# Will this change to a Trainium2 kernel pass its check?

The kernel runs 4 model parts in a row (eva02, gmlpl, whispd, pythia410) on the 8 cores of one Trainium2 chip. It is written with Tile and Bass and kept as a source tree under src/, which a build step joins into one file. The check builds it, runs it in the instruction-level simulator with the race detector on, and compares the outputs with a reference. The source before the change passes.

## The change

~~~diff
--- a/src/common/pipeline.py
+++ b/src/common/pipeline.py
@@ -22,4 +22,17 @@
                 nc.vector.wait_ge(self.products, 2 * u + 2)
                 nc.vector.wait_ge(self.first, u + 1)
                 join().then_inc(self.joined, 1)
+    def feed(self, name, steps, finished):
+        nc, done = self.kit.nc, {(self.joined, len(steps)): []}
+        for tile, count in finished:
+            done.setdefault((self.products, count), []).append(tile)
+        with self.kit.tc.tile_critical(name=name, done=done):
+            for make, _ in steps:
+                make().then_inc(self.joined, 1)
+            for i, (_, groups) in enumerate(steps):
+                nc.tensor.wait_ge(self.joined, i + 1)
+                for group in groups:
+                    for out, lhsT, rhs, start, stop in group:
+                        ins = nc.tensor.matmul(out, lhsT, rhs, start=start, stop=stop)
+                    ins.then_inc(self.products, 1)
 
--- a/src/eva02/down.py
+++ b/src/eva02/down.py
@@ -1,26 +1,31 @@
 from src.common import norm
 from src.common.dims import ALU, CORES, FP32
 from src.common.interleave import Work
-from src.common.matmul import chain
 from src.eva02.config import D, EPS, HID, HP, HT, OWN
 HALVES = (slice(0, 512), slice(512, D))
 def run(kit, bank, gram_bank):
-    nc = kit.nc
-    w = [kit.buf(f"eva02.wdown#{i}") for i in range(6)]
+    nc, last = kit.nc, HT - 1
+    w, raws, hgs = ([kit.buf(f"eva02.{n}#{i}") for i in range(k)] for n, k in (("wdown", 2 * HT), ("hidall", HT), ("hg", HT)))
     x1, y = kit.buf("eva02.x1"), kit.buf("eva02.y")
     gains = kit.vecs["eva02.g_hid.16"].rearrange("p (r t) -> p r t", t=HT)
     ps, gram = [kit.arena.bank(bank + i, [OWN, 512], FP32, "down") for i in range(2)], kit.arena.bank(gram_bank, [OWN, OWN + 1], FP32, "gram")
+    def make(t):
+        wide = gains[:, :, t].unsqueeze(2).to_broadcast([HP, CORES, OWN])
+        return lambda: nc.vector.tensor_tensor(out=hgs[t][:], in0=raws[t][:, :, :OWN], in1=wide, op=ALU.mult)
+    def product(t, r, i):
+        return ps[i][:], hgs[t][:, r, :], w[2 * t + r // 4][:, r % 4, HALVES[i]], t == 0 and r == 0, t == last and r == CORES - 1
+    steps = []
     for t in range(HT):
-        raw, hg, last = kit.buf(f"eva02.hidall#{t}"), kit.buf(f"eva02.hg#{t}"), t == HT - 1
-        nc.vector.tensor_tensor(out=hg[:], in0=raw[:, :, :OWN], in1=gains[:, :, t].unsqueeze(2).to_broadcast([HP, CORES, OWN]), op=ALU.mult)
-        kit.gate("e.down", chain(kit, gram[:], ((raw[:, r, :OWN], raw[:, r, :]) for r in range(CORES)), start=t == 0, stop=last))
-        if last:
-            mv = statistics(kit, gram, OWN)
-            pre(kit, x1, mv)
-        order = [(i, r) for i in range(2) for r in range(CORES)] if last else [(i, r) for r in range(CORES) for i in range(2)]
-        for i, r in order:
-            nc.tensor.matmul(ps[i][:], hg[:, r, :], w[2 * t + r // 4][:, r % 4, HALVES[i]], start=t == 0 and r == 0, stop=last and r == CORES - 1)
-        yield Work(4.6)
+        squares = [(gram[:], raws[t][:, r, :OWN], raws[t][:, r, :], t == 0 and r == 0, t == last and r == CORES - 1) for r in range(CORES)]
+        both = [product(t, r, i) for r in range(CORES) for i in range(2)]
+        halves = [[product(t, r, i) for r in range(CORES)] for i in range(2)]
+        steps.append((make(t), [squares, *(halves if t == last else [both])]))
+    groups = sum(len(g) for _, g in steps)
+    finished = [(gram, groups - 2), (ps[0], groups - 1), *((tile, groups) for tile in (ps[1], *w, *raws, *hgs))]
+    kit.pipe.feed("eva02_down", steps, finished)
+    yield Work(14.0)
+    mv = statistics(kit, gram, OWN)
+    pre(kit, x1, mv)
     for i, at in enumerate(HALVES):
         nc.vector.scalar_tensor_tensor(out=y[:, at], in0=ps[i][:], scalar=mv[:, 1:2], in1=x1[:, at], op0=ALU.mult, op1=ALU.add)
 def statistics(kit, gram, own):
--- a/src/eva02/terms.py
+++ b/src/eva02/terms.py
@@ -25,7 +25,7 @@
         pick = kit.consts.ident[0:2, i : i + 1].to_broadcast([2, ROWS])
         for at in HALVES:
             ps = kit.arena.bank(spread_bank, [ROWS, 512], FP32, "spread")
-            kit.nc.tensor.matmul(ps[:], pick, sums[0][:, at], start=True, stop=False)
+            kit.gate("e.terms", kit.nc.tensor.matmul(ps[:], pick, sums[0][:, at], start=True, stop=False))
             kit.nc.tensor.matmul(ps[:], pick, sums[1][:, at], start=False, stop=i == 0)
             if i == 1:
                 kit.nc.tensor.matmul(ps[:], kit.consts.ones[0:1, :ROWS], kit.vecs["eva02.b_down"][0:1, at], start=False, stop=True)
--- a/src/schedule.py
+++ b/src/schedule.py
@@ -113,7 +113,8 @@
     fill.chain(e_terms.spread(kit, 7))
     fill.add("source", w_prep.source(kit, 6))
     enter(kit, "e.down")
-    fill.chain(e_down.run(kit, 0, 2), lambda: pump("gmlpl.wu", gates["e.down"]))
+    pump("gmlpl.wu", gates["e.terms"])
+    fill.chain(e_down.run(kit, 0, 2))
 def gmlpl(kit, fill, pump, gates):
     gb, gc = g_config.PARTS
     enter(kit, "g.in")
@@ -145,6 +146,7 @@
     others = [g_out.send(kit, o, 6) for o in g_config.OTHERS], [g_out.add(kit, o, 6 + i % 2) for i, o in enumerate(g_config.OTHERS)]
     fill.add("gmlp", g_inproj.gate_half(kit, gc, Banks(kit.arena, 6, 2)), g_gate.run(kit, gc, 6, 3.0, False), *others[0], g_out.wait(4.0), *others[1])
     fill.chain(w_self.run(kit))
+    kit.nc.sync.dma_start(out=kit.outs[1][1:192:2, :], in_=kit.buf("whispd.x")[:])
     pump("whispd.wco2", gates["w.heads.q"])
     fill.finish("source", "keys")
     enter(kit, "w.cross")
@@ -168,13 +170,12 @@
     for o in g_config.OTHERS:
         kit.wires.gather(y1[at : at + o.rows], kit.buf(f"gmlpl.sum.{o.name}")[:], "R p f -> S p R f")
         at += o.rows
-    enter(kit, "p.out")
-    fill.chain(p_out.run(kit))
     at = 0
     for o in g_config.OTHERS:
         row, step = o.part.t0 + o.first, o.step
         dst = kit.outs[1][row : row + step * (o.rows - 1) + 1 : step, :]
         kit.nc.sync.dma_start(out=dst, in_=y1[at : at + o.rows].rearrange("p r f -> p (r f)"))
         at += o.rows
-    kit.nc.sync.dma_start(out=kit.outs[1][1:192:2, :], in_=kit.buf("whispd.x")[:])
+    enter(kit, "p.out")
+    fill.chain(p_out.run(kit))
 
~~~

## Review

The change moves the eva02 down products into a new critical section named eva02_down, opened by the new method feed, and moves output copies in schedule.py. The first question is what the existing pipeline class does with its semaphores products, first and joined, and who increments them.

~~~text
$ cat -n src/common/pipeline.py | sed -n '1,60p'
1	TURNS = 3
2	class Pipeline:
3	    def __init__(self, kit):
4	        self.kit = kit
5	        self.products, self.first, self.joined = (kit.tc.alloc_semaphore("pipe_" + n) for n in ("products", "first", "joined"))
6	    def run(self, name, units, finished):
7	        nc, done = self.kit.nc, {}
8	        for tile, count in finished:
9	            done.setdefault((self.joined, count), []).append(tile)
10	        done |= {(self.products, 2 * len(units)): [], (self.first, len(units)): []}
11	        with self.kit.tc.tile_critical(name=name, done=done):
12	            for u, (pair, act, join) in enumerate(units):
13	                if u >= TURNS:
14	                    nc.tensor.wait_ge(self.joined, u - TURNS + 1)
15	                    nc.scalar.wait_ge(self.joined, u - TURNS + 1)
16	                for chain in pair:
17	                    for i, (out, lhsT, rhs) in enumerate(chain):
18	                        ins = nc.tensor.matmul(out, lhsT, rhs, start=i == 0, stop=i == len(chain) - 1)
19	                    ins.then_inc(self.products, 1)
20	                nc.scalar.wait_ge(self.products, 2 * u + 1)
21	                act().then_inc(self.first, 1)
22	                nc.vector.wait_ge(self.products, 2 * u + 2)
23	                nc.vector.wait_ge(self.first, u + 1)
24	                join().then_inc(self.joined, 1)
~~~

Pipeline.run counts from zero on three semaphores allocated once, at line 5 of src/common/pipeline.py, and these lines show no clear between uses. The question is where docs/ explains tile_critical with done.

~~~text
$ grep -rnE 'tile_critical|done=|done map' docs
(library or docs, not printed)
~~~

The section on critical sections begins at line 116 of docs/trainium-docs/programming-models/02-tile.md, and its line 147 says, of done, that values count from the section's entry. The question is what rule the page gives for values in done, for tiles listed or left out, and for waits in the body.

~~~text
$ cat -n docs/trainium-docs/programming-models/02-tile.md | sed -n '114,172p'
(library or docs, not printed)
~~~

Lines 147 to 168 of docs/trainium-docs/programming-models/02-tile.md say that counts start at the section's entry, that a body must add exactly its largest listed value on each path, and that the drains stay when a tensor written in the context, or placed with alloc_sbuf_tensor_at, is missing from done. The question is what src/schedule.py traces in the eva02 part up to the down stage, and in what order.

~~~text
$ cat -n src/schedule.py | sed -n '36,115p'
36	from src.whispd import mlp as w_mlp
37	from src.whispd import plan as w_plan
38	from src.whispd import prep as w_prep
39	from src.whispd import self_attn as w_self
40	STAGES = (
41	    "boot", "e.qkv", "e.attend", "e.mix", "e.mlp", "e.down", "g.in", "g.gate", "g.out",
42	    "w.self", "w.cross", "w.mlp", "p.attend", "p.out", "end",
43	)
44	def run(tc, ins, outs):
45	    landing = e_plan.landing() + g_plan.landing() + w_plan.landing() + p_plan.landing()
46	    bufs = consts.plan("boot", "end") + Rows.plan() + BLOCKS.plan() + landing + e_plan.bufs() + g_plan.bufs() + w_plan.bufs() + p_plan.bufs()
47	    with ExitStack() as stack:
48	        plan = stack.enter_context(arena.opened(tc, bufs, STAGES))
49	        small = stack.enter_context(tc.tile_pool(name="small", bufs=6))
50	        kit = Kit(tc, ins, outs, plan, small, pid=tc.nc.partition_id(), fill=Fillers())
51	        kit.stream, kit.pipe = Stream(kit), Pipeline(kit)
52	        kit.fill.idle = lambda us: warm.idle(kit, us)
53	        y0 = tc.nc.dram_tensor("y0_all", [CORES, 80, e_config.D], BF16)
54	        y1 = tc.nc.dram_tensor("y1_all", [416, CORES, g_config.SLICE], BF16)
55	        kit.mem = tc.nc.dram_tensor("mem_all", [CORES, 128, 6, 192], BF16)
56	        dsts = [kit.buf(b.name)[:] for b in landing] + [y0[:, :, :], y1[:, :, :], kit.mem[:, :, :, :]]
57	        kit.wires = stack.enter_context(exchange.opened(tc, dsts, 48))
58	        stack.enter_context(tc.manual_schedule())
59	        begin(kit)
60	        layers(kit, y0, y1)
61	def enter(kit, stage):
62	    kit.arena.now = stage
63	def begin(kit):
64	    kit.consts = consts.Consts(kit)
65	    kit.consts.warm(kit)
66	    warm.idle(kit, 4.5)
67	    e_load.first(kit)
68	    w_load.memory(kit)
69	    kit.nc.gpsimd.memset(kit.buf("vec.rows")[:], 0.0)
70	    kit.stream.now(kit.nc.sync, ["vec.rows"], BLOCKS.moves(kit))
71	    e_load.owned(kit)
72	    for load in (e_load.stream, p_load.keys, w_load.source, g_load.stream, w_load.stream, p_load.stream):
73	        load(kit)
74	def vectors(kit):
75	    sp, load = kit.nc.sync, kit.stream.now
76	    load(sp, ["rows"], [*e_plan.ROWS.moves(kit), *g_plan.ROWS.moves(kit), *w_plan.HEAD_ROWS.moves(kit), *w_plan.ROWS.moves(kit), *p_plan.ROWS.moves(kit)])
77	    load(sp, ["gmlpl.cols"], g_plan.COLS.moves(kit))
78	    load(sp, ["whispd.cols"], w_plan.COLS.moves(kit))
79	    load(sp, ["pythia410.cols"], p_plan.COLS.moves(kit))
80	    load(sp, ["pythia410.angle"], p_load.angles(kit))
81	def layers(kit, y0, y1):
82	    fill, pump, gates = kit.fill, kit.stream.pump, kit.gates
83	    eva02(kit, fill, pump, gates)
84	    gmlpl(kit, fill, pump, gates)
85	    whispd(kit, fill, pump, gates, y0)
86	    pythia410(kit, fill, y1)
87	def eva02(kit, fill, pump, gates):
88	    kit.ropes = Ring(kit.arena, "eva02.rope", 4)
89	    enter(kit, "e.qkv")
90	    pump("eva02.wup")
91	    vectors(kit)
92	    pump("eva02.wdown#3")
93	    fill.chain(e_qkv.run(kit))
94	    e_boot.blanks(kit)
95	    e_plan.COLS.widen(kit)
96	    fill.add("q", e_qkv.rest_of_q(kit))
97	    fill.add("turn", w_prep.turn_memory(kit, 6))
98	    fill.finish("q", "turn")
99	    enter(kit, "e.attend")
100	    BLOCKS.turn(kit, 7)
101	    fill.chain(e_attend.run(kit))
102	    enter(kit, "e.mix")
103	    g_prep.lower(kit)
104	    fill.chain(e_mix.run(kit, 0, 2, lambda: warm.idle(kit, 3.5)))
105	    fill.chain(e_terms.make(kit, 6))
106	    fill.chain(g_prep.turn(kit, Banks(kit.arena, 6, 2)))
107	    warm.idle(kit, 2.0, 5)
108	    enter(kit, "e.mlp")
109	    g_prep.picks(kit)
110	    fill.chain(w_prep.causal(kit, 6))
111	    fill.chain(e_mlp.run(kit, 0), lambda: pump("pythia410.kraw", gates["e.mlp"]))
112	    w_prep.send_memory(kit)
113	    fill.chain(e_terms.spread(kit, 7))
114	    fill.add("source", w_prep.source(kit, 6))
115	    enter(kit, "e.down")
~~~

The hazards to follow are: gmlpl.wu and the loads before it landing in memory still in use, section counts, drains on tiles left out of done, and whispd.x changing later. src/schedule.py runs e_mlp at line 111, before the down stage. The question is how the tiles that the new section reads are produced in src/eva02/mlp.py, and which tiles the earlier section lists.

~~~text
$ cat -n src/eva02/mlp.py | sed -n '1,50p'
1	from src.common.dims import ACT, ALU, FP32
2	from src.common.interleave import Work
3	from src.common.pipeline import TURNS
4	from src.eva02.config import CH, HP, HT, OWN
5	N = 4 * OWN
6	WEIGHTS = ("gate", "up")
7	def run(kit, bank):
8	    h2, w = [kit.buf(f"eva02.h2all{i}") for i in range(2)], [kit.buf("eva02.w" + a) for a in WEIGHTS]
9	    probe = kit.arena.bank(bank + 6, [128, OWN], FP32, "probe")
10	    kit.gate("e.mlp", kit.nc.tensor.matmul(probe[:], kit.consts.ones[:], h2[1][:, 7, 3, :], start=True, stop=True))
11	    hids, sgs = [kit.buf(f"eva02.hid#{t}") for t in range(HT)], [kit.buf(f"eva02.sg#{i}") for i in range(TURNS)]
12	    banks = [kit.arena.bank(bank + i, [HP, N], FP32, WEIGHTS[i % 2]) for i in range(2 * TURNS)]
13	    order = [(t, g) for t in range(HT) for g in range(2)]
14	    units = [unit(kit, u, t, g, h2, w, banks, sgs, hids[t]) for u, (t, g) in enumerate(order)]
15	    finished = [(hids[t], 2 * t + 2) for t in range(HT)] + [(tile, len(order)) for tile in (*h2, *w, *banks, *sgs)]
16	    kit.pipe.run("eva02_mlp", units, finished)
17	    yield Work(15.7)
18	    for t in range(HT):
19	        kit.wires.scatter(kit.buf(f"eva02.hidall#{t}")[:, :, :OWN], hids[t][:], "R p (S j) -> S p R j", j=OWN)
20	def unit(kit, u, t, g, h2, w, banks, sgs, hid):
21	    gate, up = banks[2 * (u % TURNS)], banks[2 * (u % TURNS) + 1]
22	    sg, cols, cores, here = sgs[u % TURNS], slice(HP * t, HP * t + HP), slice(4 * g, 4 * g + 4), slice(N * g, N * g + N)
23	    def products(i, ps):
24	        out = ps[:].rearrange("p (r j) -> p r j", j=OWN)
25	        return [(out, w[i][:, c, cols], h2[c // 4][:, cores, c % 4, :]) for c in range(CH)]
26	    def act():
27	        return kit.nc.scalar.activation(sg[:], gate[:], ACT.Silu, bias=kit.vecs["eva02.b_gate"][:, t : t + 1])
28	    def join():
29	        bias = kit.vecs["eva02.b_up"][:, t : t + 1]
30	        return kit.nc.vector.scalar_tensor_tensor(out=hid[:, here], in0=up[:], scalar=bias, in1=sg[:], op0=ALU.add, op1=ALU.mult)
31	    return (products(0, gate), products(1, up)), act, join
~~~

The lifetimes of hg, hidall and wdown decide whether the tiles taken together at the head of the section share bytes. The question is what src/eva02/plan.py lists for them.

~~~text
$ cat -n src/eva02/plan.py | sed -n '1,65p'
1	from src.common.arena import Buf, ring_bufs
2	from src.common.dims import BF16, CORES, FP32, P
3	from src.common.vectors import Columns, Rows, as_row, by_partition, plain
4	from src.eva02.config import CH, D, HCH, HP, HT, KT, N, OWN
5	FIRST = Columns("eva02.first", [(n, f"eva02_{n}", 128, CH, by_partition(CH)) for n in ("g_a", "b_a")], "boot", "e.qkv")
6	COLS = Columns("eva02", [(n, f"eva02_{n}", 128, CH, by_partition(CH)) for n in ("g_m", "b_m")], "boot", "e.mix")
7	ROWS = Rows("eva02", 0, [(n, "eva02_" + n, D, as_row) for n in ("b_down", "b_o")])
8	BLOCKS = [(f"eva02.{n}", f"eva02_{n}", HT, HP, plain) for n in ("b_gate", "b_up")] + [(f"eva02.{n}", f"eva02_{n}", HCH, HP, plain) for n in ("g_hid", "b_hid")]
9	def bufs():
10	    one = [
11	        ("cs", (P, KT, 64), BF16, "boot", "e.qkv"),
12	        ("csT", (64, N), BF16, "boot", "e.qkv"),
13	        *((f"w{n}", (P, CH, P), BF16, "boot", "e.qkv") for n in "qkv"),
14	        ("wf", (P, CH, 3, P), BF16, "boot", "e.qkv"),
15	        ("hT", (P, CH, N), BF16, "e.qkv", "e.qkv"),
16	        ("cosT", (P, N), BF16, "boot", "e.qkv"),
17	        ("sinT", (P, N), BF16, "boot", "e.qkv"),
18	        ("bqkv", (1, 3, P), BF16, "boot", "e.qkv"),
19	        ("biases", (1, 3, P), BF16, "boot", "e.qkv"),
20	        ("qT", (P, N), BF16, "e.qkv", "e.attend"),
21	        ("kT", (P, N), BF16, "e.qkv", "e.attend"),
22	        ("v", (P, KT, P), BF16, "e.qkv", "e.attend"),
23	        ("wo", (P, CORES, D), BF16, "e.qkv", "e.mix"),
24	        *((f"w{n}", (P, CH, HT * HP), BF16, "e.qkv", "e.mlp") for n in ("gate", "up")),
25	        *((f"wdown#{k}", (HP, 4, D), BF16, "e.qkv", "e.down") for k in range(2 * HT)),
26	        ("wslice", (HP, HCH, P), BF16, "e.qkv", "e.mix"),
27	        ("own12", (2, P), FP32, "e.mix", "e.mlp"),
28	        ("two12", (2, 2, P), BF16, "e.mix", "e.mlp"),
29	        ("s1", (OWN, D), FP32, "e.mix", "e.down"),
30	        ("s2", (OWN, D), FP32, "e.mix", "e.down"),
31	    ]
32	    out = [Buf("eva02." + n, *rest) for n, *rest in one]
33	    out += [Buf(f"eva02.x#{i}", (P, D), BF16, "boot", "e.qkv") for i in range(KT)]
34	    out += ring_bufs("eva02.n", 2, (P, D), BF16, "e.qkv", "e.qkv")
35	    out += ring_bufs("eva02.rope", 4, (P, 320), BF16, "e.qkv", "e.qkv")
36	    out += ring_bufs("eva02.p", 3, (P, N), BF16, "e.attend", "e.attend")
37	    out += ring_bufs("eva02.pT", 3, (P, KT, P), BF16, "e.attend", "e.attend")
38	    mine = [
39	        ("xo", (OWN, D), BF16, "boot", "e.mix"),
40	        ("mixT", (P, N), BF16, "e.attend", "e.mix"),
41	        ("x1", (OWN, D), FP32, "e.mix", "e.down"),
42	        ("n2", (OWN, D), BF16, "e.mix", "e.mix"),
43	        ("h2T", (P, CH, OWN), BF16, "e.mix", "e.mlp"),
44	        ("y", (OWN, D), BF16, "e.down", "p.attend"),
45	    ]
46	    out += [Buf("eva02." + a, *rest) for a, *rest in mine]
47	    out += ring_bufs("eva02.sg", 3, (HP, 320), BF16, "e.mlp", "e.mlp")
48	    out += ring_bufs("eva02.hid", HT, (HP, N), BF16, "e.mlp", "e.down")
49	    out += ring_bufs("eva02.hg", HT, (HP, CORES, OWN), BF16, "e.down", "e.down")
50	    return out + FIRST.plan() + COLS.plan()
51	def landing():
52	    out = [Buf("eva02.all12", (2, 2, CORES, P), BF16, "boot", "e.down")]
53	    out += [Buf("eva02.mixall", (P, CORES, OWN), BF16, "boot", "e.mix")]
54	    out += [Buf(f"eva02.h2all{i}", (P, CORES, CH // 2, OWN), BF16, "boot", "e.mlp") for i in range(2)]
55	    return out + [Buf(f"eva02.hidall#{t}", (HP, CORES, OWN + 1), BF16, "boot", "e.down") for t in range(HT)]
~~~

The gain columns are read in the section through kit.vecs and are not in its finished list. The question is in which memory src/common/vectors.py keeps them and who writes it.

~~~text
$ cat -n src/common/vectors.py | sed -n '24,100p'
24	            kit.nc.gpsimd.tensor_copy(wide[:rows, at : at + n], raw[:rows, at : at + n])
25	            kit.vecs[f"{self.layer}.{name}"] = wide[:rows, at : at + n]
26	class Rows:
27	    WIDTH = 3200
28	    def __init__(self, layer, quarter, entries, start=0):
29	        self.layer, self.row, self.entries, self.at = layer, 32 * quarter, entries, {}
30	        width = start
31	        for name, _, n, _ in entries:
32	            self.at[name] = (width, n)
33	            width += n
34	        assert width <= self.WIDTH
35	    @classmethod
36	    def plan(cls):
37	        return [Buf("rows", (97, cls.WIDTH), BF16, "boot", "p.out")]
38	    def moves(self, kit):
39	        tile = kit.buf("rows")
40	        for name, key, n, how in self.entries:
41	            at, _ = self.at[name]
42	            kit.vecs[f"{self.layer}.{name}"] = tile[self.row : self.row + 1, at : at + n]
43	            yield tile[self.row : self.row + 1, at : at + n], how(kit, kit.ins[key])
44	    def ones(self, kit, n):
45	        return kit.consts.ones[self.row : self.row + 1, :n]
46	class Blocks:
47	    def __init__(self, entries):
48	        self.entries, self.at, self.n = entries, {}, 0
49	        for name, _, blocks, rows, _ in entries:
50	            self.at[name] = (self.n, blocks, rows)
51	            self.n += blocks
52	        assert self.n <= 128
53	    def plan(self):
54	        return [
55	            Buf("vec.rows", (self.n, 128), BF16, "boot", "e.attend"),
56	            Buf("vec.cols16", (128, self.n), BF16, "e.attend", "e.down"),
57	            Buf("vec.cols", (128, self.n), FP32, "e.attend", "p.out"),
58	        ]
59	    def moves(self, kit):
60	        tile = kit.buf("vec.rows")
61	        for name, key, blocks, rows, how in self.entries:
62	            at, _, _ = self.at[name]
63	            yield tile[at : at + blocks, :rows], how(kit, kit.ins[key]).rearrange("(k p) -> k p", p=rows)
64	    def turn(self, kit, bank):
65	        ps = kit.arena.bank(bank, [128, self.n], BF16, "vec")
66	        narrow, wide = kit.buf("vec.cols16"), kit.buf("vec.cols")
67	        kit.nc.tensor.transpose(ps[:], kit.buf("vec.rows")[:], kit.consts.ident[: self.n, : self.n])
68	        kit.nc.vector.tensor_copy(wide[:], ps[:])
69	        kit.nc.vector.tensor_copy(narrow[:], ps[:])
70	        for name, (at, blocks, rows) in self.at.items():
71	            kit.vecs[name] = wide[:rows, at : at + blocks]
72	            kit.vecs[name + ".16"] = narrow[:rows, at : at + blocks]
73	def by_partition(n):
74	    return lambda kit, ap: ap.rearrange("(p c) -> p c", c=n)
75	def plain(kit, ap):
76	    return ap
77	def as_row(kit, ap):
78	    return ap.rearrange("(o n) -> o n", o=1)
~~~

src/eva02/plan.py ends h2T, two12, own12 and the gate weights at e.mlp, and hg lives in e.down; vec.cols16 ends at e.down and is left out of done, as vec.cols is in src/eva02/mlp.py lines 15 and 27. A new hazard: loads under an earlier gate may overwrite the source of a send in flight. The question is how src/common/exchange.py tracks a send's source.

~~~text
$ cat -n src/common/exchange.py | sed -n '1,30p'
1	from contextlib import contextmanager
2	from src.common.dims import GROUP
3	class Wires:
4	    def __init__(self, cc):
5	        self.cc, self.left = cc, list(cc.sems)
6	    def _send(self, dst, src, **how):
7	        sem = self.left.pop(0)
8	        inc = self.cc.remote_dma_broadcast_einops(dst, src, remote_sem=sem, **how)
9	        self.cc.wait_inc(sem, inc, acquire=[dst])
10	    def gather(self, dst, src, pattern):
11	        self._send(dst, src, repeat=pattern)
12	    def scatter(self, dst, src, pattern, **sizes):
13	        self._send(dst, src, rearrange=pattern, sizes=sizes or None)
14	@contextmanager
15	def opened(tc, dsts, sends):
16	    with tc.collective(replica_groups=GROUP, shared_outs=dsts, sems=sends) as cc:
17	        yield Wires(cc)
~~~

src/common/exchange.py lines 8 and 9 pass remote_sem and acquire and no local_sem. The question is which lines of src/ call the wires, use h2T or two12, and add loads.

~~~text
$ grep -rnE 'wires\.|h2T|two12|own12|stream\.add|whole\(|def whole|pipe\.run' src
src/gmlpl/inproj.py:15:    kit.wires.gather(kit.buf("gmlpl.land")[:], hT[:].rearrange("p c j -> p (c j)"), "R p f -> S p R f")
src/gmlpl/inproj.py:33:    kit.wires.gather(kit.buf(f"gmlpl.statall.{x}")[:], stats[:].rearrange("p i k -> p (i k)"), "R p f -> S p R f")
src/gmlpl/load.py:4:    def whole(name, src):
src/gmlpl/load.py:5:        kit.stream.add("gmlpl." + name, lambda: [(kit.buf("gmlpl." + name)[:], src)])
src/gmlpl/load.py:9:        whole(name, w[:, :, bass.ds(kit.pid * CHANNELS + at, CHANNELS)])
src/gmlpl/load.py:10:    whole("wout", ins["gmlpl_w_out0"].rearrange("(m p) n -> p m n", p=128))
src/schedule.py:139:    kit.wires.gather(kit.buf("whispd.x")[:].rearrange("p (r f) -> p r f", f=g_config.SLICE), kit.buf("gmlpl.sum.odd")[:], "R p f -> S p R f")
src/schedule.py:151:    fill.chain(w_cross.run(kit, lambda: kit.wires.gather(y0[:, :, :], kit.buf("eva02.y")[:], "R p f -> S R p f")))
src/schedule.py:169:        kit.wires.gather(y1[at : at + o.rows], kit.buf(f"gmlpl.sum.{o.name}")[:], "R p f -> S p R f")
src/common/reduce.py:3:    kit.wires.scatter(every, part, "R p (S f) -> S p R f", f=width)
src/whispd/cross_attn.py:35:    kit.wires.gather(kit.buf("whispd.cmixall")[:], mixT[:, 1, :], "R p f -> S p R f")
src/whispd/mlp.py:29:    kit.wires.gather(kit.buf("whispd.y")[:, :D].rearrange("p (r f) -> p r f", f=SLICE), total[:], "R p f -> S p R f")
src/whispd/self_attn.py:37:    kit.wires.gather(kit.buf("whispd.mixall")[:], mixT[:, 0, :], "R p f -> S p R f")
src/whispd/load.py:8:        kit.stream.add("whispd.w" + n, lambda n=n, src=src: [(kit.buf("whispd.w" + n)[:], src)])
src/whispd/load.py:12:    def whole(name, src):
src/whispd/load.py:13:        kit.stream.add("whispd." + name, lambda: [(kit.buf("whispd." + name)[:], src)])
src/whispd/load.py:18:        whole(n, src[0:128])
src/whispd/load.py:19:        whole(n + "2", src[128:192])
src/whispd/load.py:20:    whole("wup", ins["whispd_w_up"].rearrange("(p c) n -> p c n", c=CH))
src/whispd/load.py:21:    whole("wdown", ins["whispd_w_down"].rearrange("(t p) n -> p t n", p=128))
src/whispd/prep.py:18:    kit.wires.gather(kit.mem[:, :, :, :], kit.buf("whispd.memT")[:], "R p c m -> S R p c m")
src/pythia410/load.py:9:    kit.stream.add("pythia410.kraw", lambda: cache(kit, "k"))
src/pythia410/load.py:11:    add, ins = kit.stream.add, kit.ins
src/pythia410/load.py:15:    def whole(name, src):
src/pythia410/load.py:19:    whole("wup", ins["pythia410_w_up"].rearrange("(p c) n -> p c n", c=CH))
src/pythia410/load.py:20:    whole("wo", ins["pythia410_w_o"][:, :])
src/pythia410/load.py:21:    whole("wdown", ins["pythia410_w_down"].rearrange("(t p) n -> p t n", p=128))
src/pythia410/out.py:33:    kit.wires.gather(yall[:], total[:], "R p f -> S p R f")
src/eva02/mix.py:11:    mixall, wo, xo, x1, n2, h2T = (kit.buf("eva02." + n) for n in ("mixall", "wo", "xo", "x1", "n2", "h2T"))
src/eva02/mix.py:26:    norm.feature_major(kit, Banks(kit.arena, turn_bank, 2), n2[:], OWN, CH, lambda c: h2T[:, c, :], kit.vecs["eva02.g_m"], kit.vecs["eva02.b_m"])
src/eva02/mix.py:28:        kit.wires.gather(kit.buf(f"eva02.h2all{i}")[:], h2T[:, 4 * i : 4 * i + 4, :], "R p c j -> S p R c j")
src/eva02/mlp.py:16:    kit.pipe.run("eva02_mlp", units, finished)
src/eva02/mlp.py:19:        kit.wires.scatter(kit.buf(f"eva02.hidall#{t}")[:, :, :OWN], hids[t][:], "R p (S j) -> S p R j", j=OWN)
src/eva02/terms.py:10:    own, two, every = (kit.buf("eva02." + n) for n in ("own12", "two12", "all12"))
src/eva02/terms.py:19:    kit.wires.gather(every[:], two[:], "R p i f -> S p i R f")
src/eva02/plan.py:27:        ("own12", (2, P), FP32, "e.mix", "e.mlp"),
src/eva02/plan.py:28:        ("two12", (2, 2, P), BF16, "e.mix", "e.mlp"),
src/eva02/plan.py:43:        ("h2T", (P, CH, OWN), BF16, "e.mix", "e.mlp"),
src/eva02/attend.py:40:            kit.wires.scatter(kit.buf("eva02.mixall")[:, :, row : row + own], mixT, "R p (S j) -> S p R j", j=own)
src/eva02/load.py:22:    def whole(name, src):
(46 lines in all)
~~~

h2T and two12, both ending at e.mlp, are send sources at src/eva02/mix.py line 28 and src/eva02/terms.py line 19. The question is where lib/concourse/tile.py describes local_sem, a send's source and its later overwriting.

~~~text
$ grep -rnE 'local_sem|remote_dma_broadcast_einops|def wait_inc|overwrit|reuse.*(send|src)|class TileCollectiveContext' lib/concourse/tile.py
(library or docs, not printed)
~~~

The class docstring in lib/concourse/tile.py (lines 633 to 636) says that a send without local_sem gets a completion semaphore from a small set of Tile's that sends share; lines 1121 and 1122, on remote_dma, say that this semaphore frees the source, so h2T and two12 likely stay guarded. One of the moved copies reads whispd.x after the self stage. The question is whether src/whispd/self_attn.py only reads x and passes x1 as the output.

~~~text
$ cat -n src/whispd/self_attn.py | sed -n '1,50p'
1	from src.common import softmax
2	from src.common.dims import ACT, FP32, P
3	from src.common.interleave import Wait, Work
4	from src.common.matmul import chain, copy_out
5	from src.whispd import common
6	from src.whispd.config import CH, HD, N
7	from src.whispd.plan import HEAD_ROWS
8	def run(kit):
9	    nc = kit.nc
10	    x = kit.buf("whispd.x")
11	    qT, kT, v, diag, pT, mixT = (kit.buf("whispd." + n) for n in ("qT", "kT", "v", "diag", "pT", "mixT"))
12	    yield Wait(2.7)
13	    yield from common.normed(kit, x[:], "a")
14	    hT = kit.buf("whispd.hT")
15	    common.heads_of(kit, 0, hT, "q", qT, "act")
16	    common.heads_of(kit, 1, hT, "k", kT, "dve")
17	    values(kit, hT)
18	    ident = kit.consts.ident[:N, :N]
19	    for slot in range(2):
20	        rows = slice(HD * slot, HD * slot + HD)
21	        ps = kit.arena.bank(2 + slot, [N, N], FP32, "score")
22	        chain(kit, ps[:], [(qT[rows, :], kT[rows, :]), (ident, kit.buf("whispd.mask")[:])])
23	        softmax.max_diag(kit, diag[:, slot, :], ps[:], N)
24	    yield Wait(0.8)
25	    for slot in range(2):
26	        rows = slice(HD * slot, HD * slot + HD)
27	        ps = kit.arena.bank(slot, [N, N], FP32, "scoreT")
28	        shift = (kit.consts.minus[:N, :N], diag[:, slot, :])
29	        chain(kit, ps[:], [(kT[rows, :], qT[rows, :]), (ident, kit.buf("whispd.maskT")[:]), shift])
30	        nc.scalar.activation(pT[:N, slot, 0, :], ps[:], ACT.Exp, scale=0.125)
31	    out, sums = kit.arena.bank(2, [P, N], FP32, "mix"), kit.arena.bank(3, [P, N], FP32, "sums")
32	    for slot in range(2):
33	        rows = slice(HD * slot, HD * slot + HD)
34	        nc.tensor.matmul(out[rows, :], v[:, rows], pT[:N, slot, 0, :], start=True, stop=True)
35	        nc.tensor.matmul(sums[rows, :], kit.consts.ones[:N, :HD], pT[:N, slot, 0, :], start=True, stop=True)
36	    common.divided(kit, mixT[:, 0, :], out[:], sums[:])
37	    kit.wires.gather(kit.buf("whispd.mixall")[:], mixT[:, 0, :], "R p f -> S p R f")
38	    yield from common.projected(kit, 0, kit.buf("whispd.mixall"), ("wo", "wo2"), "whispd.b_o", x, kit.buf("whispd.x1"))
39	def values(kit, hT):
40	    ps, w = kit.arena.bank(3, [N, P], FP32, "v"), kit.buf("whispd.wv")
41	    for i in range(2):
42	        at = common.slot(kit, i)
43	        chain(kit, ps[:, HD * i : HD * i + HD], [*((hT[:, c, :], w[:, c, at]) for c in range(CH)), (HEAD_ROWS.ones(kit, N), kit.vecs["whispd.b_v"][:, at])])
44	    copy_out(kit, "dve", kit.buf("whispd.v")[:], ps[:])
~~~

At src/whispd/self_attn.py line 38 x goes into common.projected with whispd.x1. The question is which of the two src/whispd/common.py writes there.

~~~text
$ cat -n src/whispd/common.py | sed -n '1,50p'
1	from concourse import bass
2	from src.common import norm
3	from src.common.arena import Banks
4	from src.common.dims import ALU, CORES, FP32, P
5	from src.common.interleave import Wait, Work
6	from src.common.matmul import copy_out
7	from src.whispd.config import CH, D, EPS, HD, N
8	from src.whispd.plan import HEAD_ROWS, ROWS
9	COLS = (slice(0, 512), slice(512, D))
10	def normed(kit, x, name):
11	    n, hT = kit.buf("whispd.n"), kit.buf("whispd.hT")
12	    mv = norm.row_stats(kit, x, N, D, EPS)
13	    norm.apply(kit, n[:], x, mv, N)
14	    yield Wait(2.2)
15	    norm.feature_major(kit, Banks(kit.arena, 2, 2), n[:], N, CH, lambda c: hT[:, c, :], kit.vecs["whispd.g_" + name], kit.vecs["whispd.b_" + name])
16	    yield Work(0.6)
17	def slot(kit, i):
18	    return slice(HD, 2 * HD) if i else bass.ds((kit.pid & 1) * (2 * HD), HD)
19	def heads_of(kit, bank, hT, name, out, engine):
20	    nc, w, bias = kit.nc, kit.buf("whispd.w" + name), kit.vecs["whispd.b_" + name]
21	    ps = kit.arena.bank(bank, [P, N], FP32, "heads")
22	    for c in range(CH + 1):
23	        for i in range(2):
24	            at = slot(kit, i)
25	            lhsT, rhs = (w[:, c, at], hT[:, c, :]) if c < CH else (bias[:, at], HEAD_ROWS.ones(kit, N))
26	            ins = nc.tensor.matmul(ps[HD * i : HD * i + HD, :], lhsT, rhs, start=c == 0, stop=c == CH, skip_group_check=True)
27	            kit.gate("w.heads." + name, ins)
28	    copy_out(kit, engine, out[:], ps[:])
29	def divided(kit, mixT, out, sums):
30	    inv = kit.buf("whispd.inv")
31	    kit.nc.vector.reciprocal(inv[:], sums)
32	    kit.nc.vector.tensor_tensor(out=mixT, in0=out, in1=inv[:], op=ALU.mult)
33	def projected(kit, bank, every, weights, bias, x, out):
34	    nc, w, w2 = kit.nc, *(kit.buf("whispd." + n) for n in weights)
35	    ps = [kit.arena.bank(bank + i, [N, 512], FP32, "proj") for i in range(2)]
36	    for i, at in enumerate(COLS):
37	        nc.tensor.matmul(ps[i][:, : at.stop - at.start], ROWS.ones(kit, N), kit.vecs[bias][:, at], start=True, stop=False)
38	    yield Wait(2.7)
39	    terms = [pair for j in range(CORES // 2) for pair in ((every[:, 2 * j, :], w[:, j, :]), (every[:HD, 2 * j + 1, :], w2[:, j, :]))]
40	    for i, at in enumerate(COLS):
41	        for k, (lhsT, rhs) in enumerate(terms):
42	            ins = nc.tensor.matmul(ps[i][:, : at.stop - at.start], lhsT, rhs[:, at], start=False, stop=k == len(terms) - 1)
43	            kit.gate("w." + weights[0], ins)
44	        nc.vector.tensor_tensor(out=out[:, at], in0=x[:, at], in1=ps[i][:, : at.stop - at.start], op=ALU.add)
45	    yield Work(2.6)
~~~

src/whispd/common.py line 44 reads x and writes out, so whispd.x is only read there. The eva02 HT was not shown and stays symbolic. The remaining question is how the changed kernel comes out in the check.

## Verdict

1. The change puts the eva02 down products into one section with own waits, starts the loads through gmlpl.wu behind e.terms, and moves output copies earlier.
2. Counts: joined gains one per step and products two per step plus one for the last, as listed. gram, ps[0] and ps[1] finish at total minus 2, minus 1 and total, in the order of the groups. 02-tile.md lines 147 and 157 rebase counts, so sharing with eva02_mlp is safe.
3. Inside, PE waits on joined before reading hg; Tile adds waits on earlier work (line 153), and statistics waits on gram.
4. Bytes: h2T and two12 end at e.mlp and are send sources, but exchange.py line 8 passes no local_sem, so by tile.py lines 633 to 636 each send takes a completion semaphore from a small set of Tile's that sends share, which likely frees the source; the earlier gate likely loses no guard. spread is traced before the pump.
5. Output copies: self_attn.py line 38 and common.py line 44 read whispd.x without writing it. The y1 gathers precede their copies.
6. Weightiest risk: gains lie in vec.cols16, which ends at e.down and is missing from done. Line 160 of 02-tile.md keeps the drains for a left-out tensor that is written in the context, so later reuse likely waits; eva02/mlp.py lines 15 and 27 leave out vec.cols alike, which proves nothing. The eva02 HT value and Tile's treatment of this omission stay open, weighed as small.

Forecast: passes.

## The check

~~~text
tile_stack_eva02_gmlpl_whispd_pythia410.py: 51 modules, 2003 lines
Relative error of output 0 in the simulator: 4.868e-03
Relative error of output 1 in the simulator: 6.221e-03
Relative error of output 2 in the simulator: 7.761e-03
Relative error of output 3 in the simulator: 8.249e-03
1 passed
~~~

## What the pass rests on

The check passed with four outputs near the reference, which does not show which order carries the safety. The body of feed has one PE wait, on joined, between the DVE writes of hg and the matmuls that read it. The question is whether the check fails when that wait alone is taken away.

In Pipeline.feed the wait of nc.tensor on joined for i + 1 orders each product's read of hg behind the vector multiply that writes hg for that step. 02-tile.md line 118 says Tile adds no waits between instructions of a section's body, so nothing else orders this pair. Without it PE runs on from the squares to the products with both engines free, and it should read hg while it is unwritten or being written, for a data race or an uninitialized read.

~~~diff
--- a/src/common/pipeline.py
+++ b/src/common/pipeline.py
@@ -30,7 +30,6 @@
             for make, _ in steps:
                 make().then_inc(self.joined, 1)
             for i, (_, groups) in enumerate(steps):
-                nc.tensor.wait_ge(self.joined, i + 1)
                 for group in groups:
                     for out, lhsT, rhs, start, stop in group:
                         ins = nc.tensor.matmul(out, lhsT, rhs, start=start, stop=stop)
~~~

The build likely succeeds, and the simulator then likely stops with a RaceCondition between a vector write and a PE read of an eva02 hg tile, or with an uninitialized read of one.

~~~text
tile_stack_eva02_gmlpl_whispd_pythia410.py: 51 modules, 2002 lines
E   concourse.bass_interp.WorkerRaceCondition: Worker process crashed during simulation: 2 (exit code 1), 3 (exit code 1), 4 (exit code 1), 5 (exit code 1), 6 (exit code 1)
E   Worker 2 raised bass_rust.RaceCondition: Single-core race (core 1)
E   READ(eva02_hg#0_223_1393) without proper synchronization with prior op WRITE(eva02_hg#0_223_1393) which is DVE instruction #116, but this READ is only synchronized with DVE instructions through #115.
E   Prior Instruction I-1402 : DVE TensorTensor wait:S[DMAHOSTGEN0_88]>=16 out=[dt.bfloat16@eva02_hg#0_223_1393_set:[[640, 112], [1, 640]]] in=[dt.bfloat16@eva02_hidall#0_5_114_set:[[648, 112], [81, 8], [1, 80]], dt.bfloat16@vec_cols16_125_752_set+6:[[67, 112], [3, 8], [0, 80]]] op=AluOpType.mult  update:S[pipe_joined]++1 layer=timed_kernel
E   Current Instruction I-1413 :  PE Matmult wait:S[load8]>=48 out=[dt.float32@ps_down_227_1397_set:[[512, 80], [1, 512]]] in=[dt.bfloat16@eva02_wdown#0_56_348_set:[[4096, 112], [1, 512]], dt.bfloat16@eva02_hg#0_223_1393_set:[[640, 112], [1, 80]]] start_tensor_calc=True stop_tensor_calc=False tile_size=(128, 128) tile_position=(0, 0)  layer=timed_kernel
E   Prior WRITE AP: PhysicalAccessPattern(ap=[[640, 112], [1, 640]], offset=0, dtype=dt.bfloat16, dynamic_ap_info=None, memref='eva02_hg#0_223_1393', memsetref='eva02_hg#0_223_1393_set', shape_register=None, bass_ap=None)
E   Current READ AP: PhysicalAccessPattern(ap=[[640, 112], [1, 80]], offset=0, dtype=dt.bfloat16, dynamic_ap_info=None, memref='eva02_hg#0_223_1393', memsetref='eva02_hg#0_223_1393_set', shape_register=None, bass_ap=None)
E   Shadow view of prior WRITE:928
E   Shadow view of current READ:930
E   Prior Instruction Traceback:
E     File "test_sim_stack_eva02_gmlpl_whispd_pythia410.py", line 1161, in test_tile_stack_eva02_gmlpl_whispd_pythia410
E       _rtest()
E     File "test_sim_stack_eva02_gmlpl_whispd_pythia410.py", line 867, in test_tile_stack_eva02_gmlpl_whispd_pythia410
E       _ret = tile_stack_eva02_gmlpl_whispd_pythia410_kernel(tc, ins, outs)
E     File "src/main.py:28, in tile_stack_eva02_gmlpl_whispd_pythia410_kernel
E       schedule__run(tc, ins, outs)
E     File "src/schedule.py:60, in schedule__run
E       schedule__layers(kit, y0, y1)
E     File "src/schedule.py:83, in schedule__layers
E       schedule__eva02(kit, fill, pump, gates)
E     File "src/schedule.py:117, in schedule__eva02
E       fill.chain(eva02_down__run(kit, 0, 2))
E     File "src/common/interleave.py:51, in chain
E       for what in steps:
E     File "src/eva02/down.py:25, in eva02_down__run
E       kit.pipe.feed("eva02_down", steps, finished)
E     File "src/common/pipeline.py:31, in feed
E       make().then_inc(self.joined, 1)
E     File "src/eva02/down.py:14, in <lambda>
E       return lambda: nc.vector.tensor_tensor(out=hgs[t][:], in0=raws[t][:, :, :eva02_config__OWN], in1=wide, op=common_dims__ALU.mult)
E   Current Instruction Traceback:
E     File "test_sim_stack_eva02_gmlpl_whispd_pythia410.py", line 1161, in test_tile_stack_eva02_gmlpl_whispd_pythia410
E       _rtest()
E     File "test_sim_stack_eva02_gmlpl_whispd_pythia410.py", line 867, in test_tile_stack_eva02_gmlpl_whispd_pythia410
E       _ret = tile_stack_eva02_gmlpl_whispd_pythia410_kernel(tc, ins, outs)
E     File "src/main.py:28, in tile_stack_eva02_gmlpl_whispd_pythia410_kernel
E       schedule__run(tc, ins, outs)
E     File "src/schedule.py:60, in schedule__run
E       schedule__layers(kit, y0, y1)
E     File "src/schedule.py:83, in schedule__layers
...
E     File "src/common/pipeline.py:35, in feed
E       ins = nc.tensor.matmul(out, lhsT, rhs, start=start, stop=stop)
E   caused by RuntimeError: in instruction I-1413: OpDebugInfo(OpDebugInfoData { op_name: None, tensorizer_id: None, filename: Some("tile_stack_eva02_gmlpl_whispd_pythia410.py"), lineno: Some(238), bass_funcname: Some("common_pipeline__Pipeline.feed"), kernel_name: Some("test_tile_stack_eva02_gmlpl_whispd_pythia410:timed_kernel"), 
E   (The other workers' errors are in this exception's `raised`, and on stderr.)
1 failed
~~~

## Why

In src/common/pipeline.py, feed has the vector engine write each eva02 hg tile and then increment pipe_joined; PE waits for joined to reach i + 1 before the matmuls of step i. With that wait the changed kernel passed. With that line alone removed, worker 2 raised RaceCondition on core 1: the matmul's read of hg#0 was synchronized with DVE instructions only through #115, while the write was #116. The remaining waits on that matmul and multiply, on load8 and DMAHOSTGEN0_88, did not order the pair. The runs do not isolate the done counts, the e.terms gate, the omission of vec.cols16 from done or the moved output copies.

In these runs the products held with each hg read ordered behind its multiply, and raced at hg#0 once that order was gone.

Read before the verdict: src/common/pipeline.py:1-60, docs/trainium-docs/programming-models/02-tile.md:114-172, src/schedule.py:36-115, src/eva02/mlp.py:1-50, src/eva02/plan.py:1-65, src/common/vectors.py:24-100, src/common/exchange.py:1-30, src/whispd/self_attn.py:1-50, src/whispd/common.py:1-50.
